# Will this change to a Trainium2 kernel pass its check?

The kernel runs 3 model parts in a row (vitl, musicgen, llama1b) on the 8 cores of one Trainium2 chip. It is written with Tile and Bass and kept as a source tree under src/, which a build step joins into one file. The check builds it, runs it in the instruction-level simulator with the race detector on, and compares the outputs with a reference. The source before the change passes.

## The change

~~~diff
--- a/src/common/consts.py
+++ b/src/common/consts.py
@@ -4,33 +4,18 @@
 DIAG = dict(pattern=[[-1, P]], channel_multiplier=1)
 def build(k):
     ar, pool = k.arena, k.nc.gpsimd
-    k.ident, k.eighth, k.causal, k.ones = (ar.place(n, [P, P]) for n in ("ident", "eighth", "causal", "ones"))
-    k.pair_mean, k.pair_gap = ar.place("pair_mean", [P, P], F32), ar.place("pair_gap", [P, P], F32)
-    k.minus_half = ar.place("minus_half", [P, 96], F32)
+    k.ident, k.causal, k.ones = (ar.place(n, [P, P]) for n in ("ident", "causal", "ones"))
+    k.minus_half, k.ones32 = ar.place("minus_half", [P, 1], F32), ar.place("ones32", [P, P], F32)
     k.zeros = ar.place("zeros", [P, HALF])
     (made,) = k.sems("consts", "made")
-    n = 0
-    def spots(t, *marks):
-        nonlocal n
-        for base, value in marks:
-            pool.wait_ge(made, n)
-            pool.affine_select(t[:], t[:], compare_op=ALU.not_equal, fill=value, base=base, **DIAG).then_inc(made, 1)
-            n += 1
-    everything = (k.ident, k.eighth, k.causal, k.ones, k.pair_mean, k.pair_gap, k.minus_half)
-    done = {(made, 1): whole(k.zeros), (made, 3): whole(k.ident)}
+    done = {(made, 1): whole(k.zeros), (made, 3): whole(k.ident), (made, 8): whole(k.causal, k.ones, k.ones32, k.minus_half)}
     with k.tc.tile_critical(name="consts", done=done):
-        for t, value in ((k.zeros, 0.0), (k.ident, 0.0)):
+        pool.memset(k.zeros[:], 0.0).then_inc(made, 1)
+        pool.memset(k.ident[:], 0.0).then_inc(made, 1)
+        pool.wait_ge(made, 2)
+        pool.affine_select(k.ident[:], k.ident[:], compare_op=ALU.not_equal, fill=1.0, base=0, **DIAG).then_inc(made, 1)
+        for t, value in ((k.minus_half, -0.5), (k.ones, 1.0), (k.ones32, 1.0), (k.causal, 0.0)):
             pool.memset(t[:], value).then_inc(made, 1)
-        n = 2
-        spots(k.ident, (0, 1.0))
-        for t, value in ((k.ones, 1.0), (k.minus_half, -0.5), (k.pair_mean, 0.0), (k.pair_gap, 0.0), (k.causal, 0.0), (k.eighth, 0.0)):
-            pool.memset(t[:], value).then_inc(made, 1)
-        n = 9
-        spots(k.pair_mean, (0, 0.5), (64, 0.5), (-64, 0.5))
-        spots(k.pair_gap, (0, 0.5), (64, -0.5), (-64, -0.5))
-        pool.wait_ge(made, 15)
+        pool.wait_ge(made, 7)
         pool.affine_select(k.causal[:], k.causal[:], compare_op=ALU.is_ge, fill=NEG, base=0, **DIAG).then_inc(made, 1)
-        n = 16
-        spots(k.eighth, (0, 0.125))
-        done[(made, 17)] = whole(*everything[1:])
 
--- a/src/common/outproj.py
+++ b/src/common/outproj.py
@@ -3,7 +3,7 @@
 from src.common.order import whole
 def place(k):
     (k.s_rows,) = k.sems("outproj", "rows")
-def run(k, name, w, lhs, reads, terms, bias, eps, gain, beta, keep, spins, go):
+def run(k, name, w, lhs, reads, terms, bias, eps, gain, beta, keep, spins, go, table=None):
     nc, rows = k.nc, k.s_rows
     y, turned = [k.banks.f(c)[:OWN, :] for c in range(2)], (2, 3)
     done = {(rows, 2): whole(*w.pieces, *reads, k.ones) if bias is not None else whole(*w.pieces, *reads)}
@@ -17,6 +17,8 @@
         done[(k.s_norm[3], 1)] += whole(k.banks.t[1])
         done[(rows, 2)] += whole(k.hi, k.lo) if terms[0] is k.hi else []
     with k.tc.tile_critical(name=name, done=done):
+        if table is not None:
+            nc.scalar.preload_act_table(table)
         rownorm.seed(k, y, terms, bias)
         warm.spin(k, spins[0])
         for c in range(2):
--- a/src/common/vectors.py
+++ b/src/common/vectors.py
@@ -5,30 +5,31 @@
     ("vitl_g_m", 8), ("vitl_b_m", 8), ("vitl_b_up", 4), ("musicgen_g_a", 8), ("musicgen_b_a", 8), ("musicgen_g_c", 8), ("musicgen_b_c", 8),
     ("musicgen_g_m", 8), ("musicgen_b_m", 8), ("llama1b_g_m", 16),
 )
-def load(k, group, queue, bank):
-    nc, total = k.nc, sum(n for _, n in group)
-    tag = group[0][0]
+def load(k, group, queue):
+    total, tag = sum(n for _, n in group), group[0][0]
     assert total + 4 <= P
     rows = k.arena.place("rows_" + tag, [total, P], offset=k.arena.wide + 4096 + 256 * len(k.cols))
     cols = k.arena.place("cols_" + tag, [P, total + 4], F32)
+    k.cols.append(cols)
     came, turned, copied = k.sems("vec_" + tag, "came turned copied")
-    last = 2 if group is REST else 1
-    k.cols.append(cols)
-    done = {(came, 16 * len(group)): [], (turned, 1): whole(rows, k.ident), (copied, last): whole(cols, k.banks.t[bank])}
-    with k.tc.tile_critical(name="vectors", done=done):
+    k.vec_rows[tag] = rows, cols, total, turned, copied
+    with k.tc.tile_critical(name="vectors", done={(came, 16 * len(group)): whole(rows)}):
         at = 0
         for name, n in group:
             queue.dma_start(out=rows[at : at + n, :], in_=k.ins[name].rearrange("(r c) -> r c", r=n)).then_inc(came, 16)
             k.col[name] = (cols, at)
             at += n
-        nc.tensor.wait_ge(came, 16 * len(group))
+def turn(k, group, bank):
+    nc, (rows, cols, total, turned, copied) = k.nc, k.vec_rows[group[0][0]]
+    last = 2 if group is REST else 1
+    with k.tc.tile_critical(name="vectors_turn", done={(turned, 1): whole(rows, k.ident), (copied, last): whole(cols, k.banks.t[bank])}):
         nc.tensor.transpose(k.banks.h(bank)[:, :total], rows[:], k.ident[:total, :total]).then_inc(turned, 1)
         nc.vector.wait_ge(turned, 1)
         nc.vector.tensor_copy(cols[:, :total], k.banks.h(bank)[:, :total]).then_inc(copied, 1)
         if group is REST:
-            k.col["quick"] = (cols, at)
+            k.col["quick"] = (cols, total)
             nc.vector.wait_ge(copied, 1)
-            nc.vector.tensor_scalar(cols[:, at : at + 4], vec(k, "vitl_b_up", 0, 4), 1.702, None, ALU.mult).then_inc(copied, 1)
+            nc.vector.tensor_scalar(cols[:, total : total + 4], vec(k, "vitl_b_up", 0, 4), 1.702, None, ALU.mult).then_inc(copied, 1)
 def vec(k, name, i=0, n=1):
     cols, at = k.col[name]
     return cols[:, at + i : at + i + n]
--- a/src/llama1b/gate_up.py
+++ b/src/llama1b/gate_up.py
@@ -10,16 +10,16 @@
     tokens = lambda kt: k.uAll[kt // 4][:, :SENDERS, kt % 4, :]
     order = [kt for c in range(2) for half in range(2) for kt in range(KT * half + 4 * c, KT * half + 4 * c + 4)]
     split = lambda a: a.rearrange("p (r t) -> p r t", r=SENDERS)
-    sums = k.banks.f(3)[:, :ROWS]
+    sums = k.banks.f(3)[:ROWS, :ROWS]
     pair = lambda g: k.banks.f(4 + g % 2)[:, : 4 * ROWS].rearrange("p (i t) -> p i t", i=4)
-    done = {(gain, 2 * KT): whole(k.cols[1]), (square, 2): [], (total, 1): whole(*k.usq, k.ones), (mean, 1): whole(k.banks.t[3]), (root, 2): whole(k.minus_half)}
+    done = {(gain, 2 * KT): whole(k.cols[1]), (square, 2): [], (total, 2): whole(k.usq, k.ones, k.ones32, k.diag), (mean, 2): whole(*k.banks.t[2:4]), (root, 2): whole(k.minus_half, k.ident)}
     done |= {(copied, 4): whole(k.uT, *k.uAll), (mm, PAIRS): whole(k.ug, *gates.pieces, *ups.pieces) + warm.spun(k)}
     done |= {(scaled, PAIRS): whole(k.rms, *k.banks.t[4:6]), (silu, PAIRS): [], (hid, PAIRS): whole(*k.gu, k.silu)}
     for g in range(PAIRS):
         done[(hid, g + 1)] = whole(k.hid[g]) + done.get((hid, g + 1), [])
     with k.tc.tile_critical(name="llama_gate_up", done=done):
         for c in range(2):
-            nc.scalar.activation(k.usq[c][:], k.uAll[c][:, :SENDERS, :, :], ACT.Square).then_inc(square, 1)
+            nc.scalar.activation(k.usq[:, 4 * c : 4 * c + 4, :].rearrange("p k (r t) -> p r k t", r=SENDERS), k.uAll[c][:, :SENDERS, :, :], ACT.Square).then_inc(square, 1)
             for kt in order[8 * c : 8 * c + 8]:
                 nc.vector.tensor_scalar(split(k.ug[:, kt, :]), tokens(kt % KT), vec(k, L + "g_m", kt), None, ALU.mult).then_inc(gain, 1)
         for i in range(4):
@@ -37,17 +37,24 @@
                     one = nc.tensor.matmul(pair(g)[:, i, :], (gates, ups)[i // 2].at(kt)[:, m * P : (m + 1) * P], k.ug[:, kt, :], start=n == 0, stop=n == 2 * KT - 1)
                     if g == i == n == 0:
                         one.then_inc(k.go, 1)
-                if g == i == 0:
+                if g == 0 and i == 0:
                     nc.tensor.wait_ge(square, 2)
                     for kt in range(KT):
-                        s = nc.tensor.matmul(sums, k.ones[:], k.usq[kt // 4][:, :, kt % 4, :], start=kt == 0, stop=kt == KT - 1)
+                        s = nc.tensor.matmul(sums[:, 0:1], k.usq[:, kt, :], k.ones[:, 0:1], start=kt == 0, stop=kt == KT - 1)
                     s.then_inc(total, 1)
+                if g == 0 and i == 2:
+                    nc.tensor.wait_ge(root, 2)
+                    nc.tensor.matmul(k.banks.f(2)[:, :ROWS], k.ones32[:ROWS, :], k.diag[:], start=True, stop=True).then_inc(total, 1)
             one.then_inc(mm, 1)
         nc.vector.wait_ge(total, 1)
-        nc.vector.tensor_scalar(k.rms[:], sums, 1.0 / (P * KT), EPS, ALU.mult, ALU.add).then_inc(mean, 1)
+        nc.vector.tensor_scalar(k.rms[:ROWS, 0:1], sums[:, 0:1], 1.0 / (P * KT), EPS, ALU.mult, ALU.add).then_inc(mean, 1)
         nc.gpsimd.wait_ge(mean, 1)
-        nc.gpsimd.tensor_tensor(k.rms[:], k.rms[:], k.minus_half[:], ALU.pow).then_inc(root, 2)
-        nc.vector.wait_ge(root, 2)
+        nc.gpsimd.tensor_tensor(k.rms[:ROWS, 1:2], k.rms[:ROWS, 0:1], k.minus_half[:ROWS, :1], ALU.pow).then_inc(root, 1)
+        nc.vector.wait_ge(root, 1)
+        nc.vector.tensor_scalar(k.diag[:], k.ident[:ROWS, :ROWS], k.rms[:ROWS, 1:2], None, ALU.mult).then_inc(root, 1)
+        nc.vector.wait_ge(total, 2)
+        nc.vector.tensor_copy(k.rms[:], k.banks.f(2)[:, :ROWS]).then_inc(mean, 1)
+        nc.vector.wait_ge(mean, 2)
         for g in range(PAIRS):
             gu = k.gu[g % 2]
             nc.vector.wait_ge(mm, g + 1)
--- a/src/llama1b/plan.py
+++ b/src/llama1b/plan.py
@@ -7,13 +7,14 @@
     k.uAll = [ar.place(f"uAll{c}", [P, 8, KT // 2, MINE], offset=at + 1536 * c) for c in range(2)]
     k.ug = ar.place("ug", [P, 2 * KT, ROWS], offset=at + 3072)
     k.rms = ar.place("rms", [P, ROWS], F32, offset=at + 6144)
-    k.usq = [ar.place(f"usq{c}", [P, 4, KT // 2, MINE], offset=at + 6528 + 768 * c) for c in range(2)]
+    k.usq = ar.place("usq", [P, KT, ROWS], offset=at + 6528)
     k.uSlice = ar.place("uSlice", [P, 2, ROWS], offset=at + 8064)
     k.hid = [ar.place(f"hid{g}", [P, 2 * ROWS], offset=at + 8448 + 384 * g) for g in range(PAIRS)]
     at = ar.wide
     k.uT = ar.place("uT", [P, 2 * KT, ROWS], offset=at)
     k.gu = [ar.place(f"gu{i}", [P, 4, ROWS], F32, offset=at + 3072 + 1536 * i) for i in range(2)]
     k.silu = ar.place("silu", [P, 2, ROWS], F32, offset=at + 6144)
+    k.diag = ar.place("diag", [ROWS, ROWS], F32, offset=at + 7424)
     k.lown = ar.place("lown", [ROWS, OUT], offset=at + 6912)
     at = ar.big
     k.hidAll = [ar.place(f"hidAll{g}", [P, 8, 2 * ROWS], offset=at + 3072 * g) for g in range(PAIRS)]
--- a/src/llama1b/rows.py
+++ b/src/llama1b/rows.py
@@ -1,5 +1,5 @@
 from src.common import exchange, fold, warm
-from src.common.dims import OWN, P
+from src.common.dims import ACT, OWN, P
 from src.common.order import whole
 def run(k):
     nc, ready, (turn, even, odd) = k.nc, k.s_fold, k.s_heads[:3]
@@ -7,6 +7,7 @@
     done = {(ready, 2): whole(*k.parts, k.lo), (turn, 2): warm.spun(k)} | {(k.s_pair[0], 2): whole(k.hi, *k.banks.t[:2])}
     done |= {(even, 1): whole(k.uOwn[0], k.banks.t[2]), (odd, 1): whole(k.uOwn[1], k.banks.t[3])}
     with k.tc.tile_critical(name="llama_rows", done=done):
+        nc.scalar.preload_act_table(ACT.Silu)
         fold.rows(k, y, [k.hi, k.lo], None, ready, (14, 0))
         for c in range(2):
             nc.scalar.wait_ge(ready, c + 1)
--- a/src/musicgen/blocks.py
+++ b/src/musicgen/blocks.py
@@ -1,5 +1,5 @@
 from src.common import exchange, heads, mlp, outproj, selfattn
-from src.common.dims import OWN, P
+from src.common.dims import ACT, OWN, P
 from src.common.order import whole
 from src.musicgen.config import EPS, L
 from src.vitl import blocks as common_blocks
@@ -24,7 +24,7 @@
 def cross_output(k):
     w, lhs = k.stream.w[L + "w_co"], lambda kt: k.cmix[:, kt, :OWN]
     with common_blocks.opened_h(k) as cc:
-        outproj.run(k, L + "cross_out", w, lhs, [k.cmix], [k.hi, k.lo], None, EPS, L + "g_m", L + "b_m", True, (0, 14), False)
+        outproj.run(k, L + "cross_out", w, lhs, [k.cmix], [k.hi, k.lo], None, EPS, L + "g_m", L + "b_m", True, (0, 14), False, ACT.Gelu_apprx_tanh)
         common_blocks.gather_h(k, cc)
 def feed_forward(k):
     with exchange.opened(k, [t[:] for t in k.parts]) as cc:
--- a/src/schedule.py
+++ b/src/schedule.py
@@ -14,13 +14,14 @@
 from src.vitl import finish, inputs, norm_in
 from src.vitl import plan as vitl_plan
 def place(k):
-    k.col, k.cols = {}, []
+    k.col, k.cols, k.vec_rows = {}, [], {}
     vitl_plan.place(k)
     rownorm.place(k)
     heads.place(k)
     selfattn.place(k)
     outproj.place(k)
     mlp.place(k)
+    norm_in.place(k)
     finish.place(k)
     musicgen_plan.place(k)
     llama_plan.place(k)
@@ -37,12 +38,15 @@
 def start(k):
     load = k.stream.load
     inputs.positions(k)
-    load(vitl_config.ATTENTION_WEIGHTS)
+    load(vitl_config.ATTENTION_WEIGHTS, (k.s_x[1], 16))
+    vectors.load(k, vectors.FIRST, k.nc.scalar)
     consts.build(k)
-    vectors.load(k, vectors.FIRST, k.nc.scalar, 0)
     inputs.run(k)
+    vectors.load(k, vectors.REST, k.nc.sync)
     norm_in.run(k)
-    vectors.load(k, vectors.REST, k.nc.sync, 1)
+    vectors.turn(k, vectors.FIRST, 0)
+    norm_in.gains(k)
+    vectors.turn(k, vectors.REST, 1)
     load(musicgen_config.SOURCE_WEIGHTS + vitl_config.LATER_WEIGHTS)
     load(musicgen_config.ATTENTION_WEIGHTS, (k.go, 3))
     load(musicgen_config.CROSS_WEIGHTS, (k.go, 5))
@@ -64,7 +68,7 @@
     rows_out.store(k, 0)
     musicgen.output(k)
     cross.queries(k)
-    k.stream.load(llama_config.DOWN_WEIGHTS, (k.go, 8))
+    k.stream.load(llama_config.DOWN_WEIGHTS, (k.go, 9))
     cross.attend(k)
     musicgen.cross_output(k)
     musicgen.feed_forward(k)
@@ -72,11 +76,11 @@
     with llama_rows.opened(k) as cc:
         llama_rows.run(k)
         llama_rows.send(k, cc)
-    with rows_out.opened(k, 1) as cc:
-        rows_out.gather(k, 1, cc)
     with gate_up.opened(k) as cc:
         gate_up.run(k)
         gate_up.send(k, cc)
+    with rows_out.opened(k, 1) as cc:
+        rows_out.gather(k, 1, cc)
     rows_out.store(k, 1)
     with down.opened(k) as cc:
         down.run(k)
--- a/src/vitl/blocks.py
+++ b/src/vitl/blocks.py
@@ -1,5 +1,5 @@
 from src.common import exchange, heads, mlp, outproj, selfattn
-from src.common.dims import ALU, P
+from src.common.dims import ACT, ALU, P
 from src.common.order import whole
 from src.common.vectors import vec
 from src.vitl.config import EPS, L
@@ -27,7 +27,7 @@
 def output(k):
     w, lhs = k.stream.w[L + "w_o"], lambda kt: k.mixR[:, kt, :]
     with opened_h(k) as cc:
-        outproj.run(k, L + "out", w, lhs, [k.mixR, k.own, k.bias_rows], [k.own], k.bias_rows[:, 0, :], EPS, L + "g_m", L + "b_m", True, (6, 14), True)
+        outproj.run(k, L + "out", w, lhs, [k.mixR, k.own, k.bias_rows], [k.own], k.bias_rows[:, 0, :], EPS, L + "g_m", L + "b_m", True, (6, 14), True, ACT.Sigmoid)
         gather_h(k, cc)
 def feed_forward(k):
     with exchange.opened(k, [t[:] for t in k.parts]) as cc:
--- a/src/vitl/finish.py
+++ b/src/vitl/finish.py
@@ -1,5 +1,5 @@
 from src.common import fold, rownorm, warm
-from src.common.dims import OWN
+from src.common.dims import ACT, OWN
 from src.common.order import whole
 from src.musicgen.config import EPS
 from src.musicgen.config import L as NEXT
@@ -12,6 +12,7 @@
     done[(k.s_norm[4], 2)] += warm.spun(k)[::2]
     done[(k.s_pair[0], 2)] += whole(*k.banks.t[:2])
     with k.tc.tile_critical(name="vitl_finish", done=done):
+        k.nc.scalar.preload_act_table(ACT.Exp)
         fold.rows(k, y, [k.hi, k.lo], k.bias_rows[:, 1, :], k.s_fold, (14, 12))
         rownorm.norm(k, y, k.s_fold, EPS, NEXT + "g_a", NEXT + "b_a", turned)
         rownorm.pair(k, y, False)
--- a/src/vitl/inputs.py
+++ b/src/vitl/inputs.py
@@ -1,5 +1,5 @@
 from concourse import bass
-from src.common.dims import OWN, P
+from src.common.dims import ACT, OWN, P
 from src.common.order import whole
 from src.vitl.config import L
 def positions(k):
@@ -10,6 +10,7 @@
 def run(k):
     nc = k.nc
     own, rows = k.sems("inputs", "own rows")
+    nc.scalar.preload_act_table(ACT.Exp)
     k.pid = nc.scalar.partition_id()
     with k.tc.tile_critical(name="vitl_inputs", done={(own, 16): whole(k.own), (rows, 32): whole(k.bias_rows)}):
         nc.scalar.dma_start(out=k.own[:], in_=k.ins[L + "x"][bass.ds(k.pid * OWN, OWN), :]).then_inc(own, 16)
--- a/src/vitl/norm_in.py
+++ b/src/vitl/norm_in.py
@@ -4,16 +4,15 @@
 from src.common.vectors import vec
 from src.vitl.config import EPS, L
 TILES = TOK // P
+def place(k):
+    k.s_norm_in = k.sems("vnorm", "st root norm turn even odd")
+def spot(k, kt):
+    return k.banks.h(3 + kt // 2)[:, kt % 2 * TOK : (kt % 2 + 1) * TOK]
 def run(k):
-    nc, xs = k.nc, k.xs
-    st, root, norm, turn, even, odd = k.sems("vnorm", "st root norm turn even odd")
-    banks = [k.banks.h(3 + i) for i in range(4)]
-    spot = lambda kt: banks[kt // 2][:, kt % 2 * TOK : (kt % 2 + 1) * TOK]
-    done = {(st, 9): whole(k.vst6), (root, 6): whole(k.vst2, k.minus_half), (norm, 3): whole(k.vroot), (turn, 4): whole(*xs) + warm.spun(k)}
-    done |= {(even, n + 1): whole(k.hT[4 * (n // 2) + n % 2], k.banks.t[3 + n // 2 * 2]) for n in range(4)}
-    done |= {(odd, n + 1): whole(k.hT[4 * (n // 2) + 2 + n % 2], k.banks.t[4 + n // 2 * 2]) for n in range(4)}
-    done[(even, 4)] += whole(k.cols[0])
-    done[(odd, 4)] += whole(k.cols[0])
+    nc, xs, (st, root, norm, turn, _, _) = k.nc, k.xs, k.s_norm_in
+    done = {(st, 9): whole(k.vst6), (root, 6): whole(k.vst2, k.minus_half), (norm, 3): whole(k.vroot)}
+    done |= {(turn, n + 1): whole(k.banks.t[3 + n], *(xs if n == 3 else [])) for n in range(4)}
+    done[(turn, 4)] += warm.spun(k)
     with k.tc.tile_critical(name="vitl_norm_in", done=done):
         warm.spin(k, 12)
         for t in range(TILES + 1):
@@ -31,17 +30,22 @@
                 nc.vector.tensor_scalar(xs[t - 1][:], xs[t - 1][:], k.vst2[:, t - 1, 0:1], k.vroot[:, t - 1 : t], ALU.subtract, ALU.mult).then_inc(norm, 1)
                 nc.tensor.wait_ge(norm, t)
                 for kt in range(KT):
-                    mm = nc.tensor.transpose(spot(kt)[:, (t - 1) * P : t * P], xs[t - 1][:, kt * P : (kt + 1) * P], k.ident[:])
+                    mm = nc.tensor.transpose(spot(k, kt)[:, (t - 1) * P : t * P], xs[t - 1][:, kt * P : (kt + 1) * P], k.ident[:])
                     if t == TILES and kt % 2:
                         mm.then_inc(turn, 1)
                     if t == 1 and kt == 0:
                         mm.then_inc(k.go, 1)
+def gains(k):
+    nc, (even, odd) = k.nc, k.s_norm_in[4:]
+    done = {(even, n + 1): whole(k.hT[4 * (n // 2) + n % 2], k.banks.t[3 + n // 2 * 2]) for n in range(4)}
+    done |= {(odd, n + 1): whole(k.hT[4 * (n // 2) + 2 + n % 2], k.banks.t[4 + n // 2 * 2]) for n in range(4)}
+    done[(even, 4)] += whole(k.cols[0])
+    done[(odd, 4)] += whole(k.cols[0])
+    with k.tc.tile_critical(name="vitl_gains", done=done):
         for kt in range(KT):
             gain, bias = vec(k, L + "g_a", kt), vec(k, L + "b_a", kt)
             if kt // 2 % 2:
-                nc.scalar.wait_ge(turn, kt // 2 + 1)
-                nc.scalar.activation(k.hT[kt][:], spot(kt), ACT.Identity, bias=bias, scale=gain).then_inc(odd, 1)
+                nc.scalar.activation(k.hT[kt][:], spot(k, kt), ACT.Identity, bias=bias, scale=gain).then_inc(odd, 1)
             else:
-                nc.vector.wait_ge(turn, kt // 2 + 1)
-                nc.vector.tensor_scalar(k.hT[kt][:], spot(kt), gain, bias, ALU.mult, ALU.add).then_inc(even, 1)
+                nc.vector.tensor_scalar(k.hT[kt][:], spot(k, kt), gain, bias, ALU.mult, ALU.add).then_inc(even, 1)
 
~~~

## Review

The diff adds a tile diag at ar.wide + 7424 and lown stands at ar.wide + 6912 with OUT columns in src/llama1b/plan.py; usq becomes one tile too. Which tiles are the neighbours at ar.wide in src/llama1b/plan.py?

~~~text
$ cat -n src/llama1b/plan.py | sed -n '1,40p'
1	from src.common.dims import F32, KT, P
2	from src.llama1b.config import MINE, OUT, PAIRS, ROWS
3	def place(k):
4	    ar = k.arena
5	    k.uOwn = [ar.place(f"uOwn{c}", [P, KT // 2, MINE]) for c in range(2)]
6	    at = ar.mid
7	    k.uAll = [ar.place(f"uAll{c}", [P, 8, KT // 2, MINE], offset=at + 1536 * c) for c in range(2)]
8	    k.ug = ar.place("ug", [P, 2 * KT, ROWS], offset=at + 3072)
9	    k.rms = ar.place("rms", [P, ROWS], F32, offset=at + 6144)
10	    k.usq = [ar.place(f"usq{c}", [P, 4, KT // 2, MINE], offset=at + 6528 + 768 * c) for c in range(2)]
11	    k.uSlice = ar.place("uSlice", [P, 2, ROWS], offset=at + 8064)
12	    k.hid = [ar.place(f"hid{g}", [P, 2 * ROWS], offset=at + 8448 + 384 * g) for g in range(PAIRS)]
13	    at = ar.wide
14	    k.uT = ar.place("uT", [P, 2 * KT, ROWS], offset=at)
15	    k.gu = [ar.place(f"gu{i}", [P, 4, ROWS], F32, offset=at + 3072 + 1536 * i) for i in range(2)]
16	    k.silu = ar.place("silu", [P, 2, ROWS], F32, offset=at + 6144)
17	    k.lown = ar.place("lown", [ROWS, OUT], offset=at + 6912)
18	    at = ar.big
19	    k.hidAll = [ar.place(f"hidAll{g}", [P, 8, 2 * ROWS], offset=at + 3072 * g) for g in range(PAIRS)]
20	    k.lall = ar.place("lall", [ROWS, 8, OUT], offset=ar.mid)
~~~

src/llama1b/plan.py line 17 puts lown at ar.wide + 6912 with OUT columns, and lines 13 to 16 put uT, gu and silu below; OUT was not shown there. The diff also moves vector loads and a gather, adds vectors.turn and changes a k.go threshold in src/schedule.py. What order do the stages and loads of src/schedule.py have?

~~~text
$ cat -n src/schedule.py | sed -n '14,90p'
14	from src.vitl import finish, inputs, norm_in
15	from src.vitl import plan as vitl_plan
16	def place(k):
17	    k.col, k.cols = {}, []
18	    vitl_plan.place(k)
19	    rownorm.place(k)
20	    heads.place(k)
21	    selfattn.place(k)
22	    outproj.place(k)
23	    mlp.place(k)
24	    finish.place(k)
25	    musicgen_plan.place(k)
26	    llama_plan.place(k)
27	    rows_out.place(k)
28	    k.stream = Stream(k)
29	    (k.go,) = k.sems("stream", "go")
30	def run(k):
31	    place(k)
32	    with k.tc.manual_schedule():
33	        start(k)
34	        vitl_layer(k)
35	        musicgen_layer(k)
36	        llama_layer(k)
37	def start(k):
38	    load = k.stream.load
39	    inputs.positions(k)
40	    load(vitl_config.ATTENTION_WEIGHTS)
41	    consts.build(k)
42	    vectors.load(k, vectors.FIRST, k.nc.scalar, 0)
43	    inputs.run(k)
44	    norm_in.run(k)
45	    vectors.load(k, vectors.REST, k.nc.sync, 1)
46	    load(musicgen_config.SOURCE_WEIGHTS + vitl_config.LATER_WEIGHTS)
47	    load(musicgen_config.ATTENTION_WEIGHTS, (k.go, 3))
48	    load(musicgen_config.CROSS_WEIGHTS, (k.go, 5))
49	    load(musicgen_config.MLP_WEIGHTS, (k.go, 6))
50	def vitl_layer(k):
51	    vitl.attention(k)
52	    source.run(k)
53	    vitl.output(k)
54	    vitl.feed_forward(k)
55	    with vitl.opened_h(k) as cc:
56	        finish.run(k)
57	        vitl.gather_h(k, cc)
58	    k.stream.load(llama_config.GATE_WEIGHTS, (k.go, 6))
59	def musicgen_layer(k):
60	    with rows_out.opened(k, 0) as cc:
61	        rows_out.gather(k, 0, cc)
62	    musicgen.attention(k)
63	    k.stream.load(llama_config.UP_WEIGHTS, (k.go, 7))
64	    rows_out.store(k, 0)
65	    musicgen.output(k)
66	    cross.queries(k)
67	    k.stream.load(llama_config.DOWN_WEIGHTS, (k.go, 8))
68	    cross.attend(k)
69	    musicgen.cross_output(k)
70	    musicgen.feed_forward(k)
71	def llama_layer(k):
72	    with llama_rows.opened(k) as cc:
73	        llama_rows.run(k)
74	        llama_rows.send(k, cc)
75	    with rows_out.opened(k, 1) as cc:
76	        rows_out.gather(k, 1, cc)
77	    with gate_up.opened(k) as cc:
78	        gate_up.run(k)
79	        gate_up.send(k, cc)
80	    rows_out.store(k, 1)
81	    with down.opened(k) as cc:
82	        down.run(k)
83	        down.store(k, cc)
~~~

src/schedule.py lines 58, 63 and 67 gate loads on k.go counts, and the diff raises the DOWN_WEIGHTS count to 9 and passes (k.s_x[1], 16) at line 40. Hazards: a blocked queue, and weight bytes overwritten before their last reader. How does Stream, built at line 28, use that pair, and which queue carries it?

~~~text
$ cat -n src/common/stream.py | sed -n '1,60p'
1	from src.common.arena import RING
2	from src.common.dims import P
3	from src.common.order import whole
4	SLOTS = 8
5	class Weight:
6	    def __init__(self, step):
7	        self.step, self.pieces = step, []
8	    def at(self, kt):
9	        return self.pieces[kt // self.step][:, kt % self.step, :]
10	class Stream:
11	    def __init__(self, k):
12	        self.k, self.at, self.n, self.w = k, 0, 0, {}
13	        self.sem = k.sems("stream", " ".join(f"s{i}" for i in range(SLOTS)))
14	    def load(self, plan, hold=None):
15	        nc, done, count = self.k.nc, {}, [0] * SLOTS
16	        with self.k.tc.tile_critical(name="stream", done=done):
17	            if hold is not None:
18	                nc.sync.wait_ge(*hold)
19	            for name, pieces in plan:
20	                src = self.k.ins[name]
21	                kts, cols = src.shape[0] // P, src.shape[1]
22	                view = src.rearrange("(a p) c -> p a c", p=P)
23	                step = kts // pieces
24	                w = self.w[name] = Weight(step)
25	                for i in range(pieces):
26	                    size = step * cols * 2
27	                    if self.at + size > RING:
28	                        self.at = 0
29	                    t = self.k.arena.place(f"{name}_{i}", [P, step, cols], offset=self.k.arena.ring + self.at)
30	                    self.at += size
31	                    s = self.n % SLOTS
32	                    if count[s]:
33	                        nc.sync.wait_ge(self.sem[s], 16 * count[s])
34	                    nc.sync.dma_start(out=t[:], in_=view[:, i * step : (i + 1) * step, :]).then_inc(self.sem[s], 16)
35	                    count[s] += 1
36	                    done[(self.sem[s], 16 * count[s])] = whole(t)
37	                    self.n += 1
38	                    w.pieces.append(t)
~~~

The Stream class takes a pair at src/schedule.py lines 47 to 67, and the diff uses k.go and k.s_x with new values. The counts decide whether the waits can be met. Where in src/ are k.go, k.s_x, minus_half, pair_mean, pair_gap and eighth named?

~~~text
$ grep -rnE 'k\.go\b|s_x\b|minus_half|pair_mean|pair_gap|eighth|usq\b|\bgo\b|preload_act_table|vectors\.load|k\.cols|\.ones\b' src
src/vitl/norm_in.py:12:    done = {(st, 9): whole(k.vst6), (root, 6): whole(k.vst2, k.minus_half), (norm, 3): whole(k.vroot), (turn, 4): whole(*xs) + warm.spun(k)}
src/vitl/norm_in.py:15:    done[(even, 4)] += whole(k.cols[0])
src/vitl/norm_in.py:16:    done[(odd, 4)] += whole(k.cols[0])
src/vitl/norm_in.py:28:                nc.gpsimd.tensor_tensor(k.vroot[:, t : t + 1], k.vroot[:, t : t + 1], k.minus_half[:, :1], ALU.pow).then_inc(root, 1)
src/vitl/norm_in.py:38:                        mm.then_inc(k.go, 1)
src/vitl/inputs.py:6:    came = k.s_x = k.sems("inputs_x", "0 1 2")
src/vitl/finish.py:10:    done = {(k.s_fold, 2): whole(*k.parts, k.bias_rows, k.ones, k.lo)}
src/vitl/finish.py:11:    done |= rownorm.norm_done(k, turned, k.cols[1]) | rownorm.pair_done(k, False)
src/vitl/blocks.py:20:    with k.tc.tile_critical(name="vitl_bias", done={(scaled, 1): whole(k.b_q8, k.cols[0])}):
src/vitl/blocks.py:24:        heads.project(k, L, lambda kt: k.hT[kt][:], lhs, [*k.hT, k.b_q8, k.cols[0]], (k.b_q8[:], vec(k, L + "b_k")))
src/vitl/blocks.py:25:        selfattn.attend(k, L, False, vec(k, L + "b_v"), k.cols[:1])
src/schedule.py:17:    k.col, k.cols = {}, []
src/schedule.py:29:    (k.go,) = k.sems("stream", "go")
src/schedule.py:42:    vectors.load(k, vectors.FIRST, k.nc.scalar, 0)
src/schedule.py:45:    vectors.load(k, vectors.REST, k.nc.sync, 1)
src/schedule.py:47:    load(musicgen_config.ATTENTION_WEIGHTS, (k.go, 3))
src/schedule.py:48:    load(musicgen_config.CROSS_WEIGHTS, (k.go, 5))
src/schedule.py:49:    load(musicgen_config.MLP_WEIGHTS, (k.go, 6))
src/schedule.py:58:    k.stream.load(llama_config.GATE_WEIGHTS, (k.go, 6))
src/schedule.py:63:    k.stream.load(llama_config.UP_WEIGHTS, (k.go, 7))
src/schedule.py:67:    k.stream.load(llama_config.DOWN_WEIGHTS, (k.go, 8))
src/common/mlp.py:23:        done[(hid, HT)] += whole(*k.sig, k.cols[1])
src/common/mlp.py:30:                mm.then_inc(k.go, 1)
src/common/consts.py:7:    k.ident, k.eighth, k.causal, k.ones = (ar.place(n, [P, P]) for n in ("ident", "eighth", "causal", "ones"))
src/common/consts.py:8:    k.pair_mean, k.pair_gap = ar.place("pair_mean", [P, P], F32), ar.place("pair_gap", [P, P], F32)
src/common/consts.py:9:    k.minus_half = ar.place("minus_half", [P, 96], F32)
src/common/consts.py:19:    everything = (k.ident, k.eighth, k.causal, k.ones, k.pair_mean, k.pair_gap, k.minus_half)
src/common/consts.py:26:        for t, value in ((k.ones, 1.0), (k.minus_half, -0.5), (k.pair_mean, 0.0), (k.pair_gap, 0.0), (k.causal, 0.0), (k.eighth, 0.0)):
src/common/consts.py:29:        spots(k.pair_mean, (0, 0.5), (64, 0.5), (-64, 0.5))
src/common/consts.py:30:        spots(k.pair_gap, (0, 0.5), (64, -0.5), (-64, -0.5))
src/common/consts.py:34:        spots(k.eighth, (0, 0.125))
src/common/vectors.py:12:    rows = k.arena.place("rows_" + tag, [total, P], offset=k.arena.wide + 4096 + 256 * len(k.cols))
src/common/vectors.py:16:    k.cols.append(cols)
src/common/fold.py:12:                one.then_inc(k.go, 1)
src/common/outproj.py:6:def run(k, name, w, lhs, reads, terms, bias, eps, gain, beta, keep, spins, go):
src/common/outproj.py:9:    done = {(rows, 2): whole(*w.pieces, *reads, k.ones) if bias is not None else whole(*w.pieces, *reads)}
src/common/outproj.py:10:    done |= rownorm.norm_done(k, turned, k.cols[1])
src/common/outproj.py:25:                if go and c == kt == 0:
src/common/outproj.py:26:                    one.then_inc(k.go, 1)
src/common/heads.py:24:                    one.then_inc(k.go, 1)
(49 lines in all)
~~~

src/common/stream.py lines 17-18 put the hold on nc.sync, and lines 22-38 place pieces in a ring without a per-slot reader wait. The previous grep was cut at 40 of 49 lines and omits src/common/rownorm.py, called by src/common/outproj.py line 10. The diff shrinks minus_half to one column: what width does src/common/rownorm.py use?

~~~text
$ cat -n src/common/rownorm.py | sed -n '1,80p'
1	from src.common.dims import ACT, ALU, D, F32, HALF, KT, OWN, P
2	from src.common.order import whole
3	from src.common.vectors import vec
4	def place(k):
5	    ar = k.arena
6	    k.st6, k.st2, k.root = ar.place("st6", [OWN, 2, 6], F32), ar.place("st2", [OWN, 3], F32), ar.place("root", [OWN, 1], F32)
7	    k.hn = [ar.place(f"hn{c}", [OWN, HALF]) for c in range(2)]
8	    k.hi, k.lo = ar.place("hi", [OWN, D]), ar.place("lo", [OWN, D])
9	    k.hTmp = ar.place("hTmp", [P, KT, OWN])
10	    k.hOwn = [ar.place(f"hOwn{c}", [P, KT // 2, OWN]) for c in range(2)]
11	    k.s_norm = k.sems("norm", "st root left right turn tmp gain")
12	    k.s_pair = k.sems("pair", "hi lo")
13	def seed(k, y, terms, bias=None):
14	    for c in range(2):
15	        cols = slice(HALF * c, HALF * (c + 1))
16	        for i, t in enumerate(terms):
17	            k.nc.tensor.matmul(y[c], k.ident[:OWN, :OWN], t[:OWN, cols], start=i == 0, stop=False)
18	        if bias is not None:
19	            k.nc.tensor.matmul(y[c], k.ones[0:1, :OWN], bias[:, cols], start=False, stop=False)
20	def norm(k, y, ready, eps, gain, bias, turned):
21	    nc, (st, root, left, right, turn, tmp, gained) = k.nc, k.s_norm
22	    for c in range(2):
23	        nc.vector.wait_ge(ready, c + 1)
24	        nc.vector.bn_stats(k.st6[:, c, :], y[c]).then_inc(st, 1)
25	    nc.vector.wait_ge(st, 2)
26	    nc.vector.bn_aggr(k.st2[:, 0:2], k.st6[:]).then_inc(st, 1)
27	    nc.gpsimd.wait_ge(st, 3)
28	    nc.gpsimd.tensor_scalar(k.root[:], k.st2[:, 1:2], eps, None, ALU.add).then_inc(root, 1)
29	    nc.gpsimd.wait_ge(root, 1)
30	    nc.gpsimd.tensor_tensor(k.root[:], k.root[:], k.minus_half[:OWN, :1], ALU.pow).then_inc(root, 1)
31	    nc.vector.wait_ge(root, 2)
32	    nc.vector.scalar_tensor_tensor(k.st2[:, 2:3], k.st2[:, 0:1], -1.0, k.root[:], ALU.mult, ALU.mult).then_inc(st, 1)
33	    nc.vector.tensor_scalar(k.hn[0][:], y[0], k.st2[:, 0:1], k.root[:], ALU.subtract, ALU.mult).then_inc(left, 1)
34	    nc.scalar.wait_ge(st, 4)
35	    nc.scalar.activation(k.hn[1][:], y[1], ACT.Identity, bias=k.st2[:, 2:3], scale=k.root[:]).then_inc(right, 1)
36	    for c in range(2):
37	        ps = k.banks.h(turned[c])[:, : 4 * OWN].rearrange("p (j t) -> p j t", j=4)
38	        nc.tensor.wait_ge((left, right)[c], 1)
39	        for j in range(4):
40	            one = nc.tensor.transpose(ps[:, j, :], k.hn[c][:, j * P : (j + 1) * P], k.ident[:OWN, :OWN])
41	        one.then_inc(turn, 1)
42	        part, shape = slice(4 * c, 4 * c + 4), [P, 4, OWN]
43	        nc.vector.wait_ge(turn, c + 1)
44	        nc.vector.tensor_tensor(k.hTmp[:, part, :], ps, vec(k, gain, 4 * c, 4).unsqueeze(2).to_broadcast(shape), ALU.mult).then_inc(tmp, 1)
45	        nc.vector.wait_ge(tmp, c + 1)
46	        nc.vector.tensor_tensor(k.hOwn[c][:], k.hTmp[:, part, :], vec(k, bias, 4 * c, 4).unsqueeze(2).to_broadcast(shape), ALU.add).then_inc(gained, 1)
47	def norm_done(k, turned, cols):
48	    st, root, left, right, turn, tmp, gained = k.s_norm
49	    return {
50	        (st, 4): whole(k.st6), (root, 2): whole(k.minus_half), (left, 1): [], (right, 1): whole(k.st2, k.root),
51	        (turn, 2): whole(*k.hn, k.ident), (tmp, 2): whole(*(k.banks.t[b] for b in turned)), (gained, 1): whole(k.hOwn[0]), (gained, 2): whole(k.hOwn[1], k.hTmp, cols),
52	    }
53	def pair(k, y, low=True):
54	    nc, (hi, lo) = k.nc, k.s_pair
55	    for c in range(2):
56	        cols = slice(HALF * c, HALF * (c + 1))
57	        nc.scalar.wait_ge(k.s_norm[2 + c], 1)
58	        nc.scalar.copy(k.hi[:, cols], y[c]).then_inc(hi, 1)
59	        if not low:
60	            continue
61	        nc.vector.wait_ge(hi, c + 1)
62	        nc.vector.tensor_tensor(k.lo[:, cols], y[c], k.hi[:, cols], ALU.subtract).then_inc(lo, 1)
63	def pair_done(k, low=True):
64	    hi, lo = k.s_pair
65	    return {(hi, 2): [], (lo, 2): whole(k.hi, k.lo)} if low else {(hi, 2): whole(k.hi)}
~~~

Line 38 of src/vitl/norm_in.py and line 30 of src/common/mlp.py, line 12 of src/common/fold.py, line 26 of src/common/outproj.py and line 24 of src/common/heads.py increment k.go. Where is the reshaped minus_half used?

~~~text
$ grep -rnE 'pair_mean|pair_gap|eighth|minus_half|usq\b|fold\.rows\(|mlp\.(up|down|run|hidden)|heads\.project\(|RING|ar\.(wide|mid|big|ring)|\.(wide|big|mid|ring) =|self\.(wide|big|mid|ring)' src
src/vitl/norm_in.py:12:    done = {(st, 9): whole(k.vst6), (root, 6): whole(k.vst2, k.minus_half), (norm, 3): whole(k.vroot), (turn, 4): whole(*xs) + warm.spun(k)}
src/vitl/norm_in.py:28:                nc.gpsimd.tensor_tensor(k.vroot[:, t : t + 1], k.vroot[:, t : t + 1], k.minus_half[:, :1], ALU.pow).then_inc(root, 1)
src/vitl/plan.py:4:    k.xs = [ar.place(f"xs{t}", [P, D], offset=ar.big + 2 * D * t) for t in range(3)]
src/vitl/plan.py:5:    k.hT = [ar.place(f"hT{kt}", [P, TOK], offset=ar.big + 6144 + 768 * kt) for kt in range(KT)]
src/vitl/plan.py:7:    k.own = ar.place("own", [OWN, D], offset=ar.wide + 5120)
src/vitl/finish.py:15:        fold.rows(k, y, [k.hi, k.lo], k.bias_rows[:, 1, :], k.s_fold, (14, 12))
src/vitl/blocks.py:24:        heads.project(k, L, lambda kt: k.hT[kt][:], lhs, [*k.hT, k.b_q8, k.cols[0]], (k.b_q8[:], vec(k, L + "b_k")))
src/vitl/blocks.py:34:        mlp.run(k, L, hT_all(k), k.hAll, True, 14)
src/musicgen/plan.py:5:    at = ar.wide
src/musicgen/plan.py:9:    at = ar.mid
src/musicgen/blocks.py:18:        heads.project(k, L, common_blocks.hT_all(k), lhs, [*k.hAll, *k.hT], None, 14)
src/musicgen/blocks.py:31:        mlp.run(k, L, common_blocks.hT_all(k), k.hAll, False, 14)
src/common/arena.py:2:BIG, MID, WIDE, RING = 12544, 9984, 8192, 132 * 1024
src/common/arena.py:7:        self.big = base
src/common/arena.py:8:        self.mid = self.big + BIG
src/common/arena.py:9:        self.wide = self.mid + MID
src/common/arena.py:10:        self.ring = self.wide + WIDE
src/common/arena.py:11:        self.at = self.ring + RING
src/common/stream.py:1:from src.common.arena import RING
src/common/stream.py:27:                    if self.at + size > RING:
src/common/mlp.py:9:    k.sig = [ar.place(f"sig{i}", [P, TOK], F32, offset=ar.mid + 1536 * i) for i in range(2)]
src/common/mlp.py:10:    k.hidT = ar.place("hidT", [P, HT, TOK], offset=ar.mid + 3072)
src/common/mlp.py:11:    k.part = [ar.place(f"part{g}", [P, 8, 2 * OWN], offset=ar.big + 1536 * g) for g in range(PIECES)]
src/common/mlp.py:12:    k.parts = [ar.place(f"parts{g}", [P, 8, 2 * OWN], offset=ar.big + 6144 + 1536 * g) for g in range(PIECES)]
src/common/consts.py:7:    k.ident, k.eighth, k.causal, k.ones = (ar.place(n, [P, P]) for n in ("ident", "eighth", "causal", "ones"))
src/common/consts.py:8:    k.pair_mean, k.pair_gap = ar.place("pair_mean", [P, P], F32), ar.place("pair_gap", [P, P], F32)
src/common/consts.py:9:    k.minus_half = ar.place("minus_half", [P, 96], F32)
src/common/consts.py:19:    everything = (k.ident, k.eighth, k.causal, k.ones, k.pair_mean, k.pair_gap, k.minus_half)
src/common/consts.py:26:        for t, value in ((k.ones, 1.0), (k.minus_half, -0.5), (k.pair_mean, 0.0), (k.pair_gap, 0.0), (k.causal, 0.0), (k.eighth, 0.0)):
src/common/consts.py:29:        spots(k.pair_mean, (0, 0.5), (64, 0.5), (-64, 0.5))
src/common/consts.py:30:        spots(k.pair_gap, (0, 0.5), (64, -0.5), (-64, -0.5))
src/common/consts.py:34:        spots(k.eighth, (0, 0.125))
src/common/rownorm.py:30:    nc.gpsimd.tensor_tensor(k.root[:], k.root[:], k.minus_half[:OWN, :1], ALU.pow).then_inc(root, 1)
src/common/rownorm.py:50:        (st, 4): whole(k.st6), (root, 2): whole(k.minus_half), (left, 1): [], (right, 1): whole(k.st2, k.root),
src/llama1b/rows.py:10:        fold.rows(k, y, [k.hi, k.lo], None, ready, (14, 0))
src/llama1b/plan.py:6:    at = ar.mid
src/llama1b/plan.py:10:    k.usq = [ar.place(f"usq{c}", [P, 4, KT // 2, MINE], offset=at + 6528 + 768 * c) for c in range(2)]
src/llama1b/plan.py:13:    at = ar.wide
src/llama1b/plan.py:18:    at = ar.big
src/llama1b/plan.py:20:    k.lall = ar.place("lall", [ROWS, 8, OUT], offset=ar.mid)
(44 lines in all)
~~~

src/common/rownorm.py line 30 and src/vitl/norm_in.py line 28 read one column of minus_half, so the narrow tile fits those two. Open are the nc.sync order behind the wait of src/common/stream.py line 18 for k.go 9, and the reach of k.go. Which lines use sync, k.go, or its guards?

~~~text
$ grep -rnE '\bsync\b|k\.go|gpsimd\.(dma|coll|wait)|kt == 0:|if go|g == i|dma_start|collective|s_x|fold\.(rows|own)|def opened' src
src/vitl/norm_in.py:25:                nc.gpsimd.wait_ge(st, 3 * t + 3)
src/vitl/norm_in.py:27:                nc.gpsimd.wait_ge(root, 2 * t + 1)
src/vitl/norm_in.py:37:                    if t == 1 and kt == 0:
src/vitl/norm_in.py:38:                        mm.then_inc(k.go, 1)
src/vitl/inputs.py:6:    came = k.s_x = k.sems("inputs_x", "0 1 2")
src/vitl/inputs.py:9:            k.nc.scalar.dma_start(out=k.xs[t][:], in_=k.ins[L + "x"][t * P : (t + 1) * P, :]).then_inc(came[t], 16)
src/vitl/inputs.py:15:        nc.scalar.dma_start(out=k.own[:], in_=k.ins[L + "x"][bass.ds(k.pid * OWN, OWN), :]).then_inc(own, 16)
src/vitl/inputs.py:17:            nc.scalar.dma_start(out=k.bias_rows[:, i, :], in_=k.ins[L + name].rearrange("(a f) -> a f", a=1)).then_inc(rows, 16)
src/vitl/finish.py:15:        fold.rows(k, y, [k.hi, k.lo], k.bias_rows[:, 1, :], k.s_fold, (14, 12))
src/vitl/blocks.py:16:def opened_h(k):
src/musicgen/source.py:14:        nc.scalar.dma_start(out=k.mem[:], in_=k.ins[L + "mem"][:, :]).then_inc(came, 16)
src/schedule.py:29:    (k.go,) = k.sems("stream", "go")
src/schedule.py:45:    vectors.load(k, vectors.REST, k.nc.sync, 1)
src/schedule.py:47:    load(musicgen_config.ATTENTION_WEIGHTS, (k.go, 3))
src/schedule.py:48:    load(musicgen_config.CROSS_WEIGHTS, (k.go, 5))
src/schedule.py:49:    load(musicgen_config.MLP_WEIGHTS, (k.go, 6))
src/schedule.py:58:    k.stream.load(llama_config.GATE_WEIGHTS, (k.go, 6))
src/schedule.py:63:    k.stream.load(llama_config.UP_WEIGHTS, (k.go, 7))
src/schedule.py:67:    k.stream.load(llama_config.DOWN_WEIGHTS, (k.go, 8))
src/common/rows_out.py:5:def opened(k, i):
src/common/rows_out.py:10:    k.nc.sync.dma_start(out=k.outs[i][:, :], in_=k.y_all[i][:, :, :].rearrange("r p f -> (r p) f"))
src/common/stream.py:18:                nc.sync.wait_ge(*hold)
src/common/stream.py:33:                        nc.sync.wait_ge(self.sem[s], 16 * count[s])
src/common/stream.py:34:                    nc.sync.dma_start(out=t[:], in_=view[:, i * step : (i + 1) * step, :]).then_inc(self.sem[s], 16)
src/common/mlp.py:29:            if m == kt == 0:
src/common/mlp.py:30:                mm.then_inc(k.go, 1)
src/common/vectors.py:21:            queue.dma_start(out=rows[at : at + n, :], in_=k.ins[name].rearrange("(r c) -> r c", r=n)).then_inc(came, 16)
src/common/fold.py:12:                one.then_inc(k.go, 1)
src/common/outproj.py:25:                if go and c == kt == 0:
src/common/outproj.py:26:                    one.then_inc(k.go, 1)
src/common/exchange.py:3:def opened(k, outs, stream=None):
src/common/exchange.py:4:    return k.tc.collective(replica_groups=GROUP, shared_outs=outs, sems=len(outs), stream=stream)
src/common/heads.py:24:                    one.then_inc(k.go, 1)
src/common/rownorm.py:27:    nc.gpsimd.wait_ge(st, 3)
src/common/rownorm.py:29:    nc.gpsimd.wait_ge(root, 1)
src/llama1b/down.py:11:        nc.scalar.dma_start(out=k.uSlice[:], in_=k.uT[:, bass.ds(k.pid * 2, 2), :]).then_inc(sliced, 16)
src/llama1b/down.py:23:def opened(k):
src/llama1b/down.py:27:    k.nc.sync.dma_start(out=k.outs[2].rearrange("p (r f) -> p r f", r=8), in_=k.lall[:])
src/llama1b/rows.py:10:        fold.rows(k, y, [k.hi, k.lo], None, ready, (14, 0))
src/llama1b/rows.py:21:def opened(k):
(46 lines in all)
~~~

The diff's src/llama1b/gate_up.py hunks add a second wait on root, a new read of bank 2 and a new total count; the unchanged lines between the hunks are not shown. What do the vector, tensor and scalar streams of src/llama1b/gate_up.py hold between the gains and the mean, and what guards k.go there?

~~~text
$ cat -n src/llama1b/gate_up.py | sed -n '1,75p'
1	from src.common import exchange, warm
2	from src.common.dims import ACT, ALU, KT, P
3	from src.common.order import whole
4	from src.common.vectors import vec
5	from src.llama1b.config import EPS, L, PAIRS, ROWS, SENDERS
6	def run(k):
7	    nc, w, (gain, square, total, mean, root, copied) = k.nc, k.stream.w, k.s_attend[:6]
8	    mm, scaled, silu, hid = k.s_attend[6:]
9	    gates, ups = w[L + "w_gate"], w[L + "w_up"]
10	    tokens = lambda kt: k.uAll[kt // 4][:, :SENDERS, kt % 4, :]
11	    order = [kt for c in range(2) for half in range(2) for kt in range(KT * half + 4 * c, KT * half + 4 * c + 4)]
12	    split = lambda a: a.rearrange("p (r t) -> p r t", r=SENDERS)
13	    sums = k.banks.f(3)[:, :ROWS]
14	    pair = lambda g: k.banks.f(4 + g % 2)[:, : 4 * ROWS].rearrange("p (i t) -> p i t", i=4)
15	    done = {(gain, 2 * KT): whole(k.cols[1]), (square, 2): [], (total, 1): whole(*k.usq, k.ones), (mean, 1): whole(k.banks.t[3]), (root, 2): whole(k.minus_half)}
16	    done |= {(copied, 4): whole(k.uT, *k.uAll), (mm, PAIRS): whole(k.ug, *gates.pieces, *ups.pieces) + warm.spun(k)}
17	    done |= {(scaled, PAIRS): whole(k.rms, *k.banks.t[4:6]), (silu, PAIRS): [], (hid, PAIRS): whole(*k.gu, k.silu)}
18	    for g in range(PAIRS):
19	        done[(hid, g + 1)] = whole(k.hid[g]) + done.get((hid, g + 1), [])
20	    with k.tc.tile_critical(name="llama_gate_up", done=done):
21	        for c in range(2):
22	            nc.scalar.activation(k.usq[c][:], k.uAll[c][:, :SENDERS, :, :], ACT.Square).then_inc(square, 1)
23	            for kt in order[8 * c : 8 * c + 8]:
24	                nc.vector.tensor_scalar(split(k.ug[:, kt, :]), tokens(kt % KT), vec(k, L + "g_m", kt), None, ALU.mult).then_inc(gain, 1)
25	        for i in range(4):
26	            out = k.uT[:, 4 * i : 4 * i + 4, :].rearrange("p k (r t) -> p r k t", r=SENDERS)
27	            nc.scalar.copy(out, k.uAll[i % 2][:, :SENDERS, :, :]).then_inc(copied, 1)
28	        warm.spin(k, 16)
29	        for g in range(PAIRS):
30	            if g >= 2:
31	                nc.tensor.wait_ge(scaled, g - 1)
32	            for i in range(4):
33	                m = 2 * g + i % 2
34	                for n, kt in enumerate(order):
35	                    if g == i == 0:
36	                        nc.tensor.wait_ge(gain, n + 1)
37	                    one = nc.tensor.matmul(pair(g)[:, i, :], (gates, ups)[i // 2].at(kt)[:, m * P : (m + 1) * P], k.ug[:, kt, :], start=n == 0, stop=n == 2 * KT - 1)
38	                    if g == i == n == 0:
39	                        one.then_inc(k.go, 1)
40	                if g == i == 0:
41	                    nc.tensor.wait_ge(square, 2)
42	                    for kt in range(KT):
43	                        s = nc.tensor.matmul(sums, k.ones[:], k.usq[kt // 4][:, :, kt % 4, :], start=kt == 0, stop=kt == KT - 1)
44	                    s.then_inc(total, 1)
45	            one.then_inc(mm, 1)
46	        nc.vector.wait_ge(total, 1)
47	        nc.vector.tensor_scalar(k.rms[:], sums, 1.0 / (P * KT), EPS, ALU.mult, ALU.add).then_inc(mean, 1)
48	        nc.gpsimd.wait_ge(mean, 1)
49	        nc.gpsimd.tensor_tensor(k.rms[:], k.rms[:], k.minus_half[:], ALU.pow).then_inc(root, 2)
50	        nc.vector.wait_ge(root, 2)
51	        for g in range(PAIRS):
52	            gu = k.gu[g % 2]
53	            nc.vector.wait_ge(mm, g + 1)
54	            if g >= 2:
55	                nc.vector.wait_ge(hid, g - 1)
56	            nc.vector.tensor_tensor(gu[:], pair(g), k.rms[:].unsqueeze(1).to_broadcast([P, 4, ROWS]), ALU.mult).then_inc(scaled, 1)
57	            nc.scalar.wait_ge(scaled, g + 1)
58	            if g:
59	                nc.scalar.wait_ge(hid, g)
60	            nc.scalar.activation(k.silu[:], gu[:, 0:2, :], ACT.Silu).then_inc(silu, 1)
61	            nc.vector.wait_ge(silu, g + 1)
62	            nc.vector.tensor_tensor(k.hid[g][:].rearrange("p (i t) -> p i t", i=2), k.silu[:], gu[:, 2:4, :], ALU.mult).then_inc(hid, 1)
63	def opened(k):
64	    return exchange.opened(k, [t[:] for t in k.hidAll])
65	def send(k, cc):
66	    for g in range(PAIRS):
67	        exchange.gather(cc, g, k.hidAll[g][:], k.hid[g][:])
~~~

src/llama1b/gate_up.py line 39 increments k.go at the first weight matmul, and src/common/rows_out.py line 10 and src/llama1b/down.py line 27 are other nc.sync users. Still open: whether k.go reaches 9 exactly there, lown's size OUT, and the users of bank 2. What guards the k.go increments of src/vitl/norm_in.py and src/common/outproj.py?

~~~text
$ grep -rnE 'outproj\.run\(|^ +if .*:$|OUT\b.*=|MINE\b.*=|PAIRS.*=|ROWS.*=|then_inc\(k\.go|banks\.[fh]\(|def sems|class Banks|KT =|KT, ' src
src/main.py:4:COLS, ROWS = (None, EVERYONE), (EVERYONE, None)
src/vitl/norm_in.py:1:from src.common.dims import ACT, ALU, D, HALF, KT, P, TOK
src/vitl/norm_in.py:10:    banks = [k.banks.h(3 + i) for i in range(4)]
src/vitl/norm_in.py:20:            if t < TILES:
src/vitl/norm_in.py:29:            if t:
src/vitl/norm_in.py:35:                    if t == TILES and kt % 2:
src/vitl/norm_in.py:37:                    if t == 1 and kt == 0:
src/vitl/norm_in.py:38:                        mm.then_inc(k.go, 1)
src/vitl/norm_in.py:41:            if kt // 2 % 2:
src/vitl/plan.py:1:from src.common.dims import D, F32, KT, OWN, P, TOK
src/vitl/finish.py:9:    y, turned = [k.banks.f(c)[:OWN, :] for c in range(2)], (2, 3)
src/vitl/blocks.py:30:        outproj.run(k, L + "out", w, lhs, [k.mixR, k.own, k.bias_rows], [k.own], k.bias_rows[:, 0, :], EPS, L + "g_m", L + "b_m", True, (6, 14), True)
src/musicgen/cross.py:1:from src.common.dims import ACT, ALU, AXIS_X, KT, OWN, P
src/musicgen/cross.py:11:            ps = k.banks.f(4 + g)[:, : 4 * OWN].rearrange("p (m t) -> p m t", m=4)
src/musicgen/cross.py:18:            if g:
src/musicgen/cross.py:29:    s = [k.banks.f(6 + g).rearrange("p (m r) -> p m r", m=4) for g in range(GROUPS)]
src/musicgen/cross.py:30:    turned = [k.banks.h(4 + g)[:, : 4 * P].rearrange("p (m q) -> p m q", m=4) for g in range(GROUPS)]
src/musicgen/cross.py:31:    mix = k.banks.f(2)[:, : KT * OWN].rearrange("p (m t) -> p m t", m=KT)
src/musicgen/cross.py:57:            if g:
src/musicgen/source.py:9:    ps = k.banks.h(5)[:, : MT * P].rearrange("p (k r) -> p k r", k=MT)
src/musicgen/source.py:10:    both = k.banks.f(6)[:, : 2 * P].rearrange("p (i c) -> p i c", i=2)
src/musicgen/source.py:25:                if i:
src/musicgen/plan.py:1:from src.common.dims import F32, KT, P, PAD
src/musicgen/plan.py:11:    k.cq, k.cmix = ar.place("cq", [P, KT, PAD], offset=at + 4096), ar.place("cmix", [P, KT, PAD], offset=at + 5120)
src/musicgen/blocks.py:23:    outproj.run(k, L + "out", w, lhs, [k.mixR, k.hi], [k.hi], None, EPS, L + "g_c", L + "b_c", True, (6, 14), True)
src/musicgen/blocks.py:27:        outproj.run(k, L + "cross_out", w, lhs, [k.cmix], [k.hi, k.lo], None, EPS, L + "g_m", L + "b_m", True, (0, 14), False)
src/common/selfattn.py:17:    s = lambda u: k.banks.f(u % 4)[:, : keys(u)]
src/common/selfattn.py:20:    turned = lambda u: k.banks.h(4 + u % 2)[:, : keys(u)].rearrange("p (r q) -> p r q", q=P)
src/common/selfattn.py:23:        if u >= 4:
src/common/selfattn.py:26:        if causal:
src/common/selfattn.py:34:        if u % 2:
src/common/selfattn.py:50:            if u >= 2:
src/common/selfattn.py:53:            if u + 2 < UNITS:
src/common/selfattn.py:60:            if u >= 2:
src/common/selfattn.py:65:            if u + 4 < UNITS:
src/common/selfattn.py:67:            if u:
src/common/selfattn.py:70:        mix = k.banks.f(6)[:, :TOK]
src/common/selfattn.py:79:        if bias is not None:
src/common/warm.py:6:        k.nc.tensor.matmul(k.banks.f(BANK), k.ident[:], k.zeros[:], start=True, stop=True)
src/common/arena.py:16:        if offset is None:
(136 lines in all)
~~~

src/vitl/inputs.py line 6 names k.s_x as semaphores that its own done presumably releases, while stream.py line 18 would wait on one of them from another critical. A clear not ordered with that wait is a hazard. Where does the library define tile_critical?

~~~text
$ grep -rnE 'def (tile_critical|preload_act_table|manual_schedule|collective|sem_clear|_?clear\w*|_?release\w*)\b|tile_critical' lib/concourse
(library or docs, not printed)
~~~

src/musicgen/blocks.py line 23 passes True for go, so k.go rises there too; the guards in fold.py and heads.py are not among the lines printed. The grep pointed to lib/concourse/tile_rust.pyi line 849 for tile_critical. What does it say about done and semaphore resets?

~~~text
$ cat -n lib/concourse/tile_rust.pyi | sed -n '847,926p'
(library or docs, not printed)
~~~

Lines 849-855 of lib/concourse/tile_rust.pyi give only the signature of tile_critical, so they did not show when a semaphore in done is reset. That decides the hold on k.s_x[1], incremented in src/vitl/inputs.py line 9. What do the docs say of done, resets of its semaphores, and preload_act_table?

~~~text
$ grep -rnE 'done=|in done\b|`done`|preload_act_table|(clear|reset|zero)[a-z]* .*semaphore|semaphore.*(clear|reset|another section|other section|later section)' docs
(library or docs, not printed)
~~~

docs/trainium-docs/programming-models/02-tile.md lines 147, 160 and 161 showed that done values count from a section's entry, that a tensor left out of done keeps the drains if the context writes it, and that a listed semaphore may not be cleared; they said nothing of preload_act_table. So the hold on k.s_x[1] is likely safe, and the changed done lists name the tiles of their hunks. Does the check agree?

## Verdict

1. The change splits gains and vector transposes into sections, makes the llama mean a column expanded through diag and bank 2, delays DOWN_WEIGHTS and moves a gather. 2. gate_up: vector waits total 1, raises mean 1; gpsimd raises root 1; vector writes diag, raises root 2; tensor waits root 2 at i == 2, raises total 2; vector copies bank 2 to rms, waits mean 2. The vector stream has no wait on mm before that, so no cycle; every reuse of rms has a wait. 3. gains loses its explicit turn waits; the new done releases banks 3 to 6 at turn 1 to 4, so Tile orders the readers. 4. Sync: x loads are on nc.scalar (inputs.py line 9), so s_x[1] reaches 16. k.go sites are norm_in, heads, outproj, mlp, fold and gate_up; two outproj calls pass True. Guards in fold.py and heads.py were not read, so where count 9 falls stays open, weighed as reachable by gate_up at the latest. 5. diag starts at wide + 7424, after lown at 6912 if OUT is 256 (not read); lown's writer in down was not read, so this is open but likely ordered by Tile. 6. minus_half is read as one column in rownorm.py line 30 and norm_in.py line 28. 7. What the new gather order and preload_act_table entail was not read: open, likely harmless. The DOWN wait weighs most; it likely comes out well.

Forecast: passes.

## The check

~~~text
tile_stack_vitl_musicgen_llama1b.py: 34 modules, 1062 lines
Relative error of output 0 in the simulator: 3.895e-03
Relative error of output 1 in the simulator: 6.045e-03
Relative error of output 2 in the simulator: 7.009e-03
1 passed
~~~

## What the pass rests on

The check printed 1 passed, with relative errors of 3.895e-03, 6.045e-03 and 7.009e-03, so the forecast agrees with the run, though it does not show why. The new column path in src/llama1b/gate_up.py hands diag from vector to tensor through root 2, inside one section. Does the kernel fail once tensor no longer waits there?

In src/llama1b/gate_up.py, vector writes diag and raises root to 2, and tensor waits for root 2 before its matmul of ones32 and diag into bank 2. By docs/trainium-docs/programming-models/02-tile.md, ordering the instructions of one section's body against each other is left to the kernel. Without this wait nothing orders the matmul's read of diag after vector's write, since total 1, the earlier link, runs from tensor to vector. The race detector should name diag, or the read check should find bytes that are uninitialized if the matmul runs first.

~~~diff
--- a/src/llama1b/gate_up.py
+++ b/src/llama1b/gate_up.py
@@ -43,7 +43,6 @@
                         s = nc.tensor.matmul(sums[:, 0:1], k.usq[:, kt, :], k.ones[:, 0:1], start=kt == 0, stop=kt == KT - 1)
                     s.then_inc(total, 1)
                 if g == 0 and i == 2:
-                    nc.tensor.wait_ge(root, 2)
                     nc.tensor.matmul(k.banks.f(2)[:, :ROWS], k.ones32[:ROWS, :], k.diag[:], start=True, stop=True).then_inc(total, 1)
             one.then_inc(mm, 1)
         nc.vector.wait_ge(total, 1)
~~~

The build should succeed and the run should fail on diag: likely a RaceCondition between vector's write and tensor's matmul read, or else a read of bytes that are uninitialized or another tensor's.

~~~text
tile_stack_vitl_musicgen_llama1b.py: 34 modules, 1061 lines
E   concourse.bass_interp.WorkerRaceCondition: Worker process crashed during simulation: 1 (exit code 1), 2 (exit code 1), 3 (exit code 1), 4 (exit code 1), 5 (exit code 1), 6 (exit code 1), 7 (exit code 1), 8 (exit code 1)
E   Worker 1 raised bass_rust.RaceCondition: Single-core race (core 0)
E   READ(timed_kernel/diag_170) without proper synchronization with prior op WRITE(timed_kernel/diag_170) which is DVE instruction #151, but this READ is only synchronized with DVE instructions through #149.
E   Prior Instruction I-2360 : DVE TensorScalarPtr wait:S[attend_norm]>=14 out=[dt.float32@timed_kernel/diag_170_set:[[96, 96], [1, 96]]] in=[dt.bfloat16@timed_kernel/ident_209_set:[[128, 96], [1, 96]], dt.float32@timed_kernel/rms_159_set+1:[[96, 96], [1, 1]]] op0=AluOpType.mult reverse0=False op1=AluOpType.bypass reverse1=False apply_transpose=False is_tensor_scalar_addr=False is_scalar_tensor_tensor=False is_tensor_tensor_scan=False negate_second_output=False  update:S[attend_norm]++1 layer=timed_kernel
E   Current Instruction I-2144 :  PE Matmult wait:S[heads_q]>=3 out=[dt.float32@bank2_set:[[512, 128], [1, 96]]] in=[dt.float32@timed_kernel/diag_170_set:[[96, 96], [1, 96]], dt.float32@timed_kernel/ones32_213_set:[[128, 96], [1, 128]]] start_tensor_calc=True stop_tensor_calc=True tile_size=(128, 128) tile_position=(0, 0)  update:S[attend_exp]++1 layer=timed_kernel
E   Prior WRITE AP: PhysicalAccessPattern(ap=[[96, 96], [1, 96]], offset=0, dtype=dt.float32, dynamic_ap_info=None, memref='timed_kernel/diag_170', memsetref='timed_kernel/diag_170_set', shape_register=None, bass_ap=None)
E   Current READ AP: PhysicalAccessPattern(ap=[[96, 96], [1, 96]], offset=0, dtype=dt.float32, dynamic_ap_info=None, memref='timed_kernel/diag_170', memsetref='timed_kernel/diag_170_set', shape_register=None, bass_ap=None)
E   Shadow view of prior WRITE:1185
E   Shadow view of current READ:1185
E   Prior Instruction Traceback:
E     File "test_sim_stack_vitl_musicgen_llama1b.py", line 1161, in test_tile_stack_vitl_musicgen_llama1b
E       _rtest()
E     File "test_sim_stack_vitl_musicgen_llama1b.py", line 867, in test_tile_stack_vitl_musicgen_llama1b
E       _ret = tile_stack_vitl_musicgen_llama1b_kernel(tc, ins, outs)
E     File "src/main.py:16, in tile_stack_vitl_musicgen_llama1b_kernel
E       schedule__run(common_context__Kernel(tc, ins, outs))
E     File "src/schedule.py:37, in schedule__run
E       schedule__llama_layer(k)
E     File "src/schedule.py:80, in schedule__llama_layer
E       llama1b_gate_up__run(k)
E     File "src/llama1b/gate_up.py:53, in llama1b_gate_up__run
E       nc.vector.tensor_scalar(k.diag[:], k.ident[:llama1b_config__ROWS, :llama1b_config__ROWS], k.rms[:llama1b_config__ROWS, 1:2], None, common_dims__ALU.mult).then_inc(root, 1)
E   Current Instruction Traceback:
E     File "test_sim_stack_vitl_musicgen_llama1b.py", line 1161, in test_tile_stack_vitl_musicgen_llama1b
E       _rtest()
E     File "test_sim_stack_vitl_musicgen_llama1b.py", line 867, in test_tile_stack_vitl_musicgen_llama1b
E       _ret = tile_stack_vitl_musicgen_llama1b_kernel(tc, ins, outs)
E     File "src/main.py:16, in tile_stack_vitl_musicgen_llama1b_kernel
E       schedule__run(common_context__Kernel(tc, ins, outs))
E     File "src/schedule.py:37, in schedule__run
E       schedule__llama_layer(k)
E     File "src/schedule.py:80, in schedule__llama_layer
E       llama1b_gate_up__run(k)
E     File "src/llama1b/gate_up.py:46, in llama1b_gate_up__run
E       nc.tensor.matmul(k.banks.f(2)[:, :llama1b_config__ROWS], k.ones32[:llama1b_config__ROWS, :], k.diag[:], start=True, stop=True).then_inc(total, 1)
E   caused by RuntimeError: in instruction I-2144: OpDebugInfo(OpDebugInfoData { op_name: None, tensorizer_id: None, filename: Some("tile_stack_vitl_musicgen_llama1b.py"), lineno: Some(564), bass_funcname: Some("llama1b_gate_up__run"), kernel_name: Some("test_tile_stack_vitl_musicgen_llama1b:timed_kernel"), 
E   (The other workers' errors are in this exception's `raised`, and on stderr.)
1 failed
~~~

## Why

In src/llama1b/gate_up.py, vector writes diag and raises root to 2; tensor waits for that count before the matmul that reads diag, writes bank 2 and raises total to 2. Vector waits for that total before it copies bank 2 into rms. With only tensor's wait on root removed, workers 1 to 8 crashed, and worker 1 raised a RaceCondition: the PE read of diag was not synchronized with the DVE write. This run bears out that one wait; no run isolates the split of vitl_norm_in, the k.go count 9, the hold on k.s_x[1], the moved gather or diag's placement. In gate_up.py, before and after the change, the mean's steps pass between tensor, vector and gpsimd through waits on total, mean and root; both versions passed, and the changed one failed without tensor's wait on root.

Read before the verdict: src/llama1b/plan.py:1-40, src/schedule.py:14-90, src/common/stream.py:1-60, src/common/rownorm.py:1-80, src/llama1b/gate_up.py:1-75, lib/concourse/tile_rust.pyi:847-926.
